# Will this change to a Trainium2 kernel pass its check?

The kernel runs 3 model parts in a row (ditl, santa, persimmon) on the 8 cores of one Trainium2 chip. It is written with Tile and Bass and kept as a source tree under src/, which a build step joins into one file. The check builds it, runs it in the instruction-level simulator with the race detector on, and compares the outputs with a reference. The source before the change passes.

## The change

~~~diff
--- a/src/common/exchange.py
+++ b/src/common/exchange.py
@@ -9,8 +9,6 @@
     Due.total[key] = Due.total.get(key, 0) + inc
     if wait:
         cc.wait_inc(cc.sems[slot], Due.total.pop(key), acquire=[acquire], acquire_for_writing=list(sources))
-def settle(cc, slot, *dst):
-    cc.wait_inc(cc.sems[slot], Due.total.pop((id(cc), slot)), acquire=list(dst))
 def gather(cc, slot, dst, src, pattern, wait=True, acquire=None):
     inc = cc.remote_dma_broadcast_einops(dst, src, remote_sem=cc.sems[slot], repeat=pattern)
     _land(cc, slot, inc, wait, dst if acquire is None else acquire)
--- a/src/santa/ffn.py
+++ b/src/santa/ffn.py
@@ -2,50 +2,29 @@
 from src.common.section import section
 from src.common.types import ACT, ADD
 from src.santa import config as cfg
-def moving(m, g, k):
-    return getattr(m, f"h2s{g}" + "ab"[k // 8])[:, :, k % 8, :]
 def gelu(env, m, s, g, n, bank, bias):
     out = getattr(m, f"hid{g}{n // 2}")[:, n % 2, :].rearrange("p (t s i) -> p s t i", t=3, s=8)
     return env.nc.scalar.activation(out, bank[:, 0:384].rearrange("p (s t i) -> p s t i", s=8, t=3), ACT.Gelu_apprx_tanh, bias=m.cols[:, bias + n : bias + n + 1])
-def up_first(env, m, bias):
-    nc, a = env.nc, env.arena
-    ws = [env.stream.get(f"b_up{j}") for j in range(4)]
-    with section(env, "b_up1", 0) as s:
-        for half in range(2):
-            for n in range(4):
-                for k in range(8 * half, 8 * half + 8):
-                    last = nc.tensor.matmul(a.bank(4 + n)[:, 0:384], ws[k // 4][:, k % 4, n * 128 : (n + 1) * 128], moving(m, 1, k), start=k == 0, stop=k == cfg.KT - 1)
-                if half:
-                    nc.scalar.wait_ge(s.pe.sem, s.pe.up(last))
-                    s.act.up(gelu(env, m, s, 1, n, a.bank(4 + n), bias))
-                    s.free(s.act, *a.banks(4 + n))
-                    if n % 2:
-                        s.free(s.act, getattr(m, f"hid1{n // 2}"))
-                if half and n == 0:
-                    nc.gpsimd.wait_ge(s.pe.sem, s.pe.n)
-        env.stream.go(nc.tensor)
-        s.free(s.pe, m.h2s1a, m.h2s1b, *ws)
-        s.free(s.act, m.cols)
 def up(env, m, g, part, bias):
-    nc, a = env.nc, env.arena
+    nc, a, h2s = env.nc, env.arena, (m.h2s0, m.h2s1)[g]
     ws = [env.stream.get(f"b_up{j}") for j in range(4)]
     with section(env, f"b_up{g}{part}", part % 2) as s:
         groups = Groups(env, s, (4, 5))
         for n in (2 * part, 2 * part + 1):
             def matmuls(bank):
                 for k in range(cfg.KT):
-                    last = nc.tensor.matmul(bank[:, 0:384], ws[k // 4][:, k % 4, n * 128 : (n + 1) * 128], moving(m, g, k), start=k == 0, stop=k == cfg.KT - 1)
+                    last = nc.tensor.matmul(bank[:, 0:384], ws[k // 4][:, k % 4, n * 128 : (n + 1) * 128], h2s[:, :, k, :], start=k == 0, stop=k == cfg.KT - 1)
                 return last
             groups.run(matmuls, (nc.scalar, s.act, lambda bank: [gelu(env, m, s, g, n, bank, bias)]))
             s.free(s.act, a.psum[4 + n % 2])
         if g == 0 and part == 3:
             nc.scalar.preload_act_table(ACT.Exp)
         env.stream.go(nc.tensor)
-        s.free(s.pe, *(getattr(m, f"h2s{g}{h}") for h in "ab"), *ws)
+        s.free(s.pe, h2s, *ws)
         s.free(s.act, getattr(m, f"hid{g}{part}"), m.cols)
 def down(env, m, g, nb, between=None):
     nc, a, hids = env.nc, env.arena, [getattr(m, f"hid{g}{i}") for i in range(4)]
-    part = (m.part0, m.part1, m.part2, m.part0)[nb] if g else (m.part0, m.part1)[nb % 2]
+    part = getattr(m, f"part{g}{nb % (4, 3)[g]}")
     ws = [env.stream.get(f"b_down{j}") for j in range(4)]
     with section(env, f"b_down{g}{nb}", nb % 2) as s:
         groups = Groups(env, s, (6, 7) if nb % 2 == 0 else (7, 6))
--- a/src/santa/layer.py
+++ b/src/santa/layer.py
@@ -39,11 +39,11 @@
     persimmon_weights.keys(env)
     warm.up(env, 16, 3)
     at = {name: env.pack_b.at[name][0] for name in env.pack_b.at}
-    with tc.collective(replica_groups=ALL, shared_outs=[env.y0_all[:, :, :], m.h2s1a[:], m.h2s1b[:]], sems=3) as cc:
+    with tc.collective(replica_groups=ALL, shared_outs=[env.y0_all[:, :, :], m.h2s1[:], m.h2s0[:]], sems=3) as cc:
         ditl.finish(env, cc, 1)
         out.run(env, m, x, (at["g_m"], at["b_m"]))
-        for slot, (dst, src) in ((0, (m.h2s1a, m.h2a)), (2, (m.h2s1b, m.h2b))):
-            exchange.gather(cc, slot, dst[:], src[:, 1], "R p k i -> S p R k i")
+        for slot, g, dst in ((0, 1, m.h2s1), (2, 0, m.h2s0)):
+            exchange.gather(cc, slot, dst[:], m.h2[:, g], "R p k i -> S p R k i")
     env.b_up = at["b_up"]
     persimmon.coefficients(env)
     persimmon.turn_keys(env)
@@ -63,16 +63,11 @@
         env.nc.sync.dma_start(out=env.outs[1][384 * g : 384 * g + 384, cols].rearrange("(r i) f -> r i f", i=48), in_=env.y1[g][nb])
 def block_1(env):
     tc, m, stream = env.tc, env.santa, env.stream
-    stream.behind(m.h2a, m.h2b)
+    stream.behind(m.h2)
     weights.down(env)
-    landing = [m.h2s0a[:], m.h2s0b[:], m.z0[:], m.z1[:], m.z2[:], m.z3[:], env.y1[1][0:2]]
-    with tc.collective(replica_groups=ALL, shared_outs=landing, sems=7) as cc:
-        ffn.up_first(env, m, env.b_up)
-        stream.pause()
-        for wait, (dst, src) in enumerate(((m.h2s0a, m.h2a), (m.h2s0b, m.h2b))):
-            exchange.gather(cc, 6, dst[:], src[:, 0], "R p k i -> S p R k i", wait=False)
-        exchange.settle(cc, 6, m.h2s0a[:], m.h2s0b[:])
-        for part in (2, 3):
+    landing = [m.z0[:], m.z1[:], m.z2[:], m.z3[:], env.y1[1][0:2]]
+    with tc.collective(replica_groups=ALL, shared_outs=landing, sems=6) as cc:
+        for part in range(4):
             ffn.up(env, m, 1, part, env.b_up)
             stream.pause()
         ditl.store(env, (0,))
--- a/src/santa/ln.py
+++ b/src/santa/ln.py
@@ -28,10 +28,9 @@
         eng.wait_ge(s.pe.sem, n)
         for k in range(8 * (b // 2) + 5 * (b % 2), 8 * (b // 2) + (5, 8)[b % 2]):
             gain, bias = (m.cols[:, i + k : i + k + 1] for i in cols)
-            out, src = (m.h2a, m.h2b)[k // 8][:, :, k % 8, :], banks[k].rearrange("p (g i) -> p g i", g=2)[:, :, 0:48]
+            out, src = m.h2[:, :, k, :], banks[k].rearrange("p (g i) -> p g i", g=2)[:, :, 0:48]
             if b % 2 == 0:
                 s.dve.up(nc.vector.tensor_scalar(out=out, in0=src, scalar1=gain, scalar2=bias, op0=MUL, op1=ADD))
             else:
                 s.act.up(nc.scalar.activation(out, src, ACT.Identity, bias=bias, scale=gain))
-        s.free((s.dve, s.act)[b % 2], (m.h2a, m.h2b)[b // 2])
 
--- a/src/santa/out.py
+++ b/src/santa/out.py
@@ -32,8 +32,8 @@
         s.free(s.pe, m.brow, *a.banks(4, 5, 6, 7))
         ln.second(env, m, s, cols, warm.pace(env, 3))
         s.free(s.pe, m.xn2, c.ident, c.ones, c.blocks, *a.banks(2))
-        s.free(s.dve, m.x1, m.xn2, m.work, m.cols, c.power3, *a.banks(0, 2))
-        s.free(s.act, m.cols, *a.banks(0, 2))
+        s.free(s.dve, m.x1, m.xn2, m.work, m.cols, m.h2, c.power3, *a.banks(0, 2))
+        s.free(s.act, m.h2, m.cols, *a.banks(0, 2))
         s.free(s.pool, c.power3, c.minus_half)
 def add_bias(env, m):
     nc, a = env.nc, env.arena
--- a/src/santa/plan.py
+++ b/src/santa/plan.py
@@ -32,13 +32,12 @@
     "mix1": ([128, 2, 384], BF16, A + 68 * KB + 512),
     "x1": ([128, 2048], F32, A + 12 * KB),
     "xn2": ([128, 2048], BF16, A + 20 * KB),
-    "h2a": ([128, 2, 8, 48], BF16, A + 24 * KB),
-    "h2b": ([128, 2, 8, 48], BF16, A + 25 * KB + 512),
-    **{f"h2s{g}{h}": ([128, 8, 8, 48], BF16, A + (52 - 12 * g + 6 * i) * KB) for g in range(2) for i, h in enumerate("ab")},
+    "h2": ([128, 2, 16, 48], BF16, A + 24 * KB),
+    "h2s1": ([128, 8, 16, 48], BF16, A + 40 * KB),
+    "h2s0": ([128, 8, 16, 48], BF16, A + 52 * KB),
     **{f"hid{g}{i}": ([128, 2, 384], BF16, A + (28 + 6 * g) * KB + 1536 * i) for g in range(2) for i in range(4)},
-    "part0": ([128, 3, 512], BF16, A + 20 * KB),
-    "part1": ([128, 3, 512], BF16, A + 23 * KB),
-    "part2": ([128, 3, 512], BF16, A),
+    **{f"part1{i}": ([128, 3, 512], BF16, A + (20, 23, 0)[i] * KB) for i in range(3)},
+    **{f"part0{i}": ([128, 3, 512], BF16, A + (52 + 3 * i) * KB) for i in range(4)},
     **{f"z{i}": ([128, 3, 512], BF16, A + (64 + 3 * i) * KB) for i in range(4)},
     **{f"y{i}": ([128, 512], BF16, A + (4 + i) * KB) for i in range(4)},
 }
~~~

## Review

The change merges the two halves of the second layer-norm output and of its gathered copies, moves the group 0 gather into the earlier collective and gives the down-projection partials of group 0 new addresses. The question is what src/santa/plan.py places around these offsets.

~~~text
$ cat -n src/santa/plan.py | sed -n '1,80p'
1	from src.common.types import BF16, F32, KB
2	A = 4 * KB
3	T = A + 196 * KB
4	TABLE = {
5	    "wf": ([128, 8, 512], BF16, A + 44 * KB),
6	    "ga": ([128, 2, 2, 8], BF16, A + 58 * KB + 512),
7	    "ga32": ([128, 2, 2, 8], F32, A + 58 * KB + 576),
8	    "fold": ([128, 2, 256], F32, A + 59 * KB),
9	    "rows": ([44, 128], BF16, A + 96 * KB),
10	    "cols": ([128, 44], F32, T + 6688),
11	    "bias": ([128, 4], F32, T + 6880),
12	    "work": ([128, 64], F32, A + 8 * KB),
13	    "brow": ([128, 1024], BF16, A),
14	    "xn": ([128, 1024], BF16, A + 6 * KB),
15	    "xt": ([128, 2, 8, 48], BF16, A + 40 * KB),
16	    "xs0": ([128, 8, 8, 48], BF16, A + 12 * KB),
17	    "xs1": ([128, 8, 8, 48], BF16, A + 18 * KB),
18	    "kv": ([128, 2, 96], BF16, A + 42 * KB),
19	    "kvs": ([128, 8, 2, 96], BF16, A + 64 * KB),
20	    "q": ([128, 2, 768], BF16, A + 28 * KB),
21	    "kt": ([128, 768], BF16, A + 31 * KB),
22	    "vt": ([128, 768], BF16, A + 32 * KB + 512),
23	    "v": ([128, 6, 128], BF16, A + 34 * KB),
24	    "mixes": ([128, 8, 2, 128], BF16, A + 36 * KB),
25	    "p": ([128, 3, 768], BF16, A + 18 * KB),
26	    "pt": ([128, 2, 768], BF16, A + 24 * KB),
27	    "mixq": ([128, 2, 128], BF16, A + 52 * KB),
28	    "nm": ([128, 12], F32, A + 52 * KB + 512),
29	    "sums": ([128, 12], F32, A + 52 * KB + 576),
30	    "rec": ([128, 12], F32, A + 52 * KB + 640),
31	    "mix0": ([128, 2, 384], BF16, A + 67 * KB),
32	    "mix1": ([128, 2, 384], BF16, A + 68 * KB + 512),
33	    "x1": ([128, 2048], F32, A + 12 * KB),
34	    "xn2": ([128, 2048], BF16, A + 20 * KB),
35	    "h2a": ([128, 2, 8, 48], BF16, A + 24 * KB),
36	    "h2b": ([128, 2, 8, 48], BF16, A + 25 * KB + 512),
37	    **{f"h2s{g}{h}": ([128, 8, 8, 48], BF16, A + (52 - 12 * g + 6 * i) * KB) for g in range(2) for i, h in enumerate("ab")},
38	    **{f"hid{g}{i}": ([128, 2, 384], BF16, A + (28 + 6 * g) * KB + 1536 * i) for g in range(2) for i in range(4)},
39	    "part0": ([128, 3, 512], BF16, A + 20 * KB),
40	    "part1": ([128, 3, 512], BF16, A + 23 * KB),
41	    "part2": ([128, 3, 512], BF16, A),
42	    **{f"z{i}": ([128, 3, 512], BF16, A + (64 + 3 * i) * KB) for i in range(4)},
43	    **{f"y{i}": ([128, 512], BF16, A + (4 + i) * KB) for i in range(4)},
44	}
~~~

plan.py keeps the old names at fixed offsets from A; h2s0 in the change spans A+52 KB to A+64 KB, the bytes of the new part00 to part03. The question is in what order src/santa/layer.py runs the up and down steps and which collectives stand around them.

~~~text
$ cat -n src/santa/layer.py | sed -n '1,80p'
1	from src.common import exchange, warm
2	from src.common.types import ALL
3	from src.ditl import layer as ditl
4	from src.persimmon import layer as persimmon
5	from src.persimmon import weights as persimmon_weights
6	from src.santa import attention, ffn, fold, ln, out, plan, qkv, weights
7	def load(env):
8	    env.santa = env.arena.table("b", plan.TABLE)
9	    env.pack_b = fold.load(env, env.santa)
10	    env.nc.vector.memset(env.santa.mixes[:], 0.0)
11	def early(env):
12	    nc, m = env.nc, env.santa
13	    env.pack_b.turn(nc, env.arena.bank(3), env.consts.ident)
14	    fold.bias(env, m)
15	    weights.out(env, range(4))
16	def attention_half(env):
17	    tc, m, x = env.tc, env.santa, env.ditl.y
18	    with tc.collective(replica_groups=ALL, shared_outs=[m.xs0[:], m.xs1[:], m.kvs[:], m.mixes[:]], sems=4) as cc:
19	        warm.up(env, 2, 7)
20	        ln.first(env, m, x)
21	        exchange.gather(cc, 0, m.xs1[:], m.xt[:, 1], "R p k i -> S p R k i")
22	        env.pack_b.out(env.nc, m.cols[:], "b_q", "b_m")
23	        fold.bias_out(env, m)
24	        qkv.keys_values(env, m)
25	        exchange.gather(cc, 1, m.kvs[:], m.kv[:], "R p k t -> S p R k t")
26	        exchange.gather(cc, 2, m.xs0[:], m.xt[:, 0], "R p k i -> S p R k i")
27	        out.load(env, m)
28	        persimmon.load(env)
29	        env.stream.behind(m.xt, m.kv)
30	        weights.out(env, range(4, 8))
31	        weights.up(env, (0, 1))
32	        warm.up(env, 24, 3)
33	        qkv.later(env, m)
34	        attention.run(env, m)
35	        for g, mix in ((1, m.mix1), (0, m.mix0)):
36	            exchange.scatter(cc, 3, m.mixes[:, :, :, 64 * g : 64 * g + 48], mix[:], "R p h (S i) -> S p R h i", wait=g == 0, acquire=m.mixes[:])
37	    env.stream.behind(m.mix0, m.mix1)
38	    weights.up(env, (2, 3))
39	    persimmon_weights.keys(env)
40	    warm.up(env, 16, 3)
41	    at = {name: env.pack_b.at[name][0] for name in env.pack_b.at}
42	    with tc.collective(replica_groups=ALL, shared_outs=[env.y0_all[:, :, :], m.h2s1a[:], m.h2s1b[:]], sems=3) as cc:
43	        ditl.finish(env, cc, 1)
44	        out.run(env, m, x, (at["g_m"], at["b_m"]))
45	        for slot, (dst, src) in ((0, (m.h2s1a, m.h2a)), (2, (m.h2s1b, m.h2b))):
46	            exchange.gather(cc, slot, dst[:], src[:, 1], "R p k i -> S p R k i")
47	    env.b_up = at["b_up"]
48	    persimmon.coefficients(env)
49	    persimmon.turn_keys(env)
50	    out.add_bias(env, m)
51	    warm.up(env, 4, 3)
52	def down(env, cc, slot, g, nb, between=None):
53	    m = env.santa
54	    part = ffn.down(env, m, g, nb, between)
55	    exchange.scatter(cc, slot, getattr(m, f"z{nb}")[:], part[:], "R (S i) t f -> S (R i) t f", i=16)
56	def add_up(env, cc, slot, g, nb, which):
57	    m, dst = env.santa, env.y1[g][nb]
58	    y = ffn.add_up(env, m, g, nb, which, env.persimmon.work if g else None)
59	    exchange.to_core_0(env, cc, slot, [dst[r] for r in range(8)], y, dst)
60	def store(env, g, nb):
61	    cols = slice(nb * 512, (nb + 1) * 512)
62	    with exchange.on_core_0(env):
63	        env.nc.sync.dma_start(out=env.outs[1][384 * g : 384 * g + 384, cols].rearrange("(r i) f -> r i f", i=48), in_=env.y1[g][nb])
64	def block_1(env):
65	    tc, m, stream = env.tc, env.santa, env.stream
66	    stream.behind(m.h2a, m.h2b)
67	    weights.down(env)
68	    landing = [m.h2s0a[:], m.h2s0b[:], m.z0[:], m.z1[:], m.z2[:], m.z3[:], env.y1[1][0:2]]
69	    with tc.collective(replica_groups=ALL, shared_outs=landing, sems=7) as cc:
70	        ffn.up_first(env, m, env.b_up)
71	        stream.pause()
72	        for wait, (dst, src) in enumerate(((m.h2s0a, m.h2a), (m.h2s0b, m.h2b))):
73	            exchange.gather(cc, 6, dst[:], src[:, 0], "R p k i -> S p R k i", wait=False)
74	        exchange.settle(cc, 6, m.h2s0a[:], m.h2s0b[:])
75	        for part in (2, 3):
76	            ffn.up(env, m, 1, part, env.b_up)
77	            stream.pause()
78	        ditl.store(env, (0,))
79	        for nb in range(4):
80	            down(env, cc, nb, 1, nb)
~~~

The order also needs the down step itself. This part of src/santa/ffn.py is read to see which engines write part and the hid tiles, and when they are freed.

~~~text
$ cat -n src/santa/ffn.py | sed -n '1,80p'
1	from src.common.groups import Groups
2	from src.common.section import section
3	from src.common.types import ACT, ADD
4	from src.santa import config as cfg
5	def moving(m, g, k):
6	    return getattr(m, f"h2s{g}" + "ab"[k // 8])[:, :, k % 8, :]
7	def gelu(env, m, s, g, n, bank, bias):
8	    out = getattr(m, f"hid{g}{n // 2}")[:, n % 2, :].rearrange("p (t s i) -> p s t i", t=3, s=8)
9	    return env.nc.scalar.activation(out, bank[:, 0:384].rearrange("p (s t i) -> p s t i", s=8, t=3), ACT.Gelu_apprx_tanh, bias=m.cols[:, bias + n : bias + n + 1])
10	def up_first(env, m, bias):
11	    nc, a = env.nc, env.arena
12	    ws = [env.stream.get(f"b_up{j}") for j in range(4)]
13	    with section(env, "b_up1", 0) as s:
14	        for half in range(2):
15	            for n in range(4):
16	                for k in range(8 * half, 8 * half + 8):
17	                    last = nc.tensor.matmul(a.bank(4 + n)[:, 0:384], ws[k // 4][:, k % 4, n * 128 : (n + 1) * 128], moving(m, 1, k), start=k == 0, stop=k == cfg.KT - 1)
18	                if half:
19	                    nc.scalar.wait_ge(s.pe.sem, s.pe.up(last))
20	                    s.act.up(gelu(env, m, s, 1, n, a.bank(4 + n), bias))
21	                    s.free(s.act, *a.banks(4 + n))
22	                    if n % 2:
23	                        s.free(s.act, getattr(m, f"hid1{n // 2}"))
24	                if half and n == 0:
25	                    nc.gpsimd.wait_ge(s.pe.sem, s.pe.n)
26	        env.stream.go(nc.tensor)
27	        s.free(s.pe, m.h2s1a, m.h2s1b, *ws)
28	        s.free(s.act, m.cols)
29	def up(env, m, g, part, bias):
30	    nc, a = env.nc, env.arena
31	    ws = [env.stream.get(f"b_up{j}") for j in range(4)]
32	    with section(env, f"b_up{g}{part}", part % 2) as s:
33	        groups = Groups(env, s, (4, 5))
34	        for n in (2 * part, 2 * part + 1):
35	            def matmuls(bank):
36	                for k in range(cfg.KT):
37	                    last = nc.tensor.matmul(bank[:, 0:384], ws[k // 4][:, k % 4, n * 128 : (n + 1) * 128], moving(m, g, k), start=k == 0, stop=k == cfg.KT - 1)
38	                return last
39	            groups.run(matmuls, (nc.scalar, s.act, lambda bank: [gelu(env, m, s, g, n, bank, bias)]))
40	            s.free(s.act, a.psum[4 + n % 2])
41	        if g == 0 and part == 3:
42	            nc.scalar.preload_act_table(ACT.Exp)
43	        env.stream.go(nc.tensor)
44	        s.free(s.pe, *(getattr(m, f"h2s{g}{h}") for h in "ab"), *ws)
45	        s.free(s.act, getattr(m, f"hid{g}{part}"), m.cols)
46	def down(env, m, g, nb, between=None):
47	    nc, a, hids = env.nc, env.arena, [getattr(m, f"hid{g}{i}") for i in range(4)]
48	    part = (m.part0, m.part1, m.part2, m.part0)[nb] if g else (m.part0, m.part1)[nb % 2]
49	    ws = [env.stream.get(f"b_down{j}") for j in range(4)]
50	    with section(env, f"b_down{g}{nb}", nb % 2) as s:
51	        groups = Groups(env, s, (6, 7) if nb % 2 == 0 else (7, 6))
52	        for t in range(3):
53	            def matmuls(bank):
54	                for k in range(cfg.HID):
55	                    last = nc.tensor.matmul(bank, hids[k // 2][:, k % 2, t * 128 : (t + 1) * 128], ws[k // 2][:, k % 2, nb * 512 : (nb + 1) * 512], start=k == 0, stop=k == cfg.HID - 1)
56	                return last
57	            groups.run(matmuls, (nc.scalar, s.act, lambda bank: [nc.scalar.copy(part[:, t, :], bank)]))
58	            if between and t == 0:
59	                between(s)
60	            s.free(s.act, a.psum[groups.banks[t % 2]])
61	        env.stream.go(nc.tensor)
62	        s.free(s.pe, *hids, *ws)
63	        s.free(s.act, part)
64	    return part
65	def add_up(env, m, g, nb, which, stats=None):
66	    nc, a, fold, rows = env.nc, env.arena, env.consts.fold, slice(64 * g, 64 * g + 48)
67	    z, ps, cols = getattr(m, f"z{nb}"), env.arena.bank(4 + nb % 2), slice(nb * 512, (nb + 1) * 512)
68	    y = getattr(m, f"y{nb}")
69	    with section(env, f"b_sum{g}{nb}", which) as s:
70	        for t in range(3):
71	            last = nc.tensor.matmul(ps[rows], fold[:, t, :], z[:, t, :], start=t == 0, stop=t == 2)
72	        if g == 0 and nb == 3:
73	            env.stream.go(nc.tensor)
74	        nc.vector.wait_ge(s.pe.sem, s.pe.up(last))
75	        n = s.dve.up(nc.vector.tensor_tensor(out=y[rows], in0=ps[rows], in1=m.x1[rows, cols], op=ADD))
76	        if stats is not None:
77	            nc.vector.wait_ge(s.dve.sem, n)
78	            s.dve.up(nc.vector.bn_stats(out=stats[rows, 6 * nb : 6 * nb + 6], in_=y[rows]))
79	            s.free(s.dve, stats)
80	        s.free(s.pe, z, fold)
~~~

In layer.py the old block has one up_first and two up parts for group 1; the change has four up parts, each with a stream.go and a stream.pause. The question is where the stream class and every go, pause and behind stand in src/.

~~~text
$ grep -rnE 'stream\.(go|pause|behind)|def (go|pause|behind)|class Stream|h2a|h2b|h2s|up_first|settle' src
src/ditl/layer.py:47:        env.stream.behind(m.xt)
src/ditl/layer.py:66:    env.stream.behind(m.mix0, m.mix1)
src/common/stream.py:6:class Stream:
src/common/stream.py:12:    def behind(self, *sources):
src/common/stream.py:17:    def pause(self):
src/common/stream.py:22:    def go(self, engine):
src/common/exchange.py:12:def settle(cc, slot, *dst):
src/santa/layer.py:29:        env.stream.behind(m.xt, m.kv)
src/santa/layer.py:37:    env.stream.behind(m.mix0, m.mix1)
src/santa/layer.py:42:    with tc.collective(replica_groups=ALL, shared_outs=[env.y0_all[:, :, :], m.h2s1a[:], m.h2s1b[:]], sems=3) as cc:
src/santa/layer.py:45:        for slot, (dst, src) in ((0, (m.h2s1a, m.h2a)), (2, (m.h2s1b, m.h2b))):
src/santa/layer.py:66:    stream.behind(m.h2a, m.h2b)
src/santa/layer.py:68:    landing = [m.h2s0a[:], m.h2s0b[:], m.z0[:], m.z1[:], m.z2[:], m.z3[:], env.y1[1][0:2]]
src/santa/layer.py:70:        ffn.up_first(env, m, env.b_up)
src/santa/layer.py:71:        stream.pause()
src/santa/layer.py:72:        for wait, (dst, src) in enumerate(((m.h2s0a, m.h2a), (m.h2s0b, m.h2b))):
src/santa/layer.py:74:        exchange.settle(cc, 6, m.h2s0a[:], m.h2s0b[:])
src/santa/layer.py:77:            stream.pause()
src/santa/layer.py:81:            stream.pause()
src/santa/layer.py:92:        stream.pause()
src/santa/layer.py:96:        stream.pause()
src/santa/layer.py:100:        stream.pause()
src/santa/layer.py:104:        stream.pause()
src/santa/layer.py:109:        stream.pause()
src/santa/layer.py:113:        stream.pause()
src/santa/layer.py:119:        stream.pause()
src/santa/layer.py:126:        stream.pause()
src/santa/layer.py:131:        stream.pause()
src/santa/plan.py:35:    "h2a": ([128, 2, 8, 48], BF16, A + 24 * KB),
src/santa/plan.py:36:    "h2b": ([128, 2, 8, 48], BF16, A + 25 * KB + 512),
src/santa/plan.py:37:    **{f"h2s{g}{h}": ([128, 8, 8, 48], BF16, A + (52 - 12 * g + 6 * i) * KB) for g in range(2) for i, h in enumerate("ab")},
src/santa/ln.py:31:            out, src = (m.h2a, m.h2b)[k // 8][:, :, k % 8, :], banks[k].rearrange("p (g i) -> p g i", g=2)[:, :, 0:48]
src/santa/ln.py:36:        s.free((s.dve, s.act)[b % 2], (m.h2a, m.h2b)[b // 2])
src/santa/ffn.py:6:    return getattr(m, f"h2s{g}" + "ab"[k // 8])[:, :, k % 8, :]
src/santa/ffn.py:10:def up_first(env, m, bias):
src/santa/ffn.py:26:        env.stream.go(nc.tensor)
src/santa/ffn.py:27:        s.free(s.pe, m.h2s1a, m.h2s1b, *ws)
src/santa/ffn.py:43:        env.stream.go(nc.tensor)
src/santa/ffn.py:44:        s.free(s.pe, *(getattr(m, f"h2s{g}{h}") for h in "ab"), *ws)
src/santa/ffn.py:61:        env.stream.go(nc.tensor)
(41 lines in all)
~~~

The question is which up and down calls follow in the rest of the block, in which order, and which collectives and slots they use. Lines 76 to 130 of src/santa/layer.py are read; the file goes on after them, with a pause at line 131.

~~~text
$ cat -n src/santa/layer.py | sed -n '76,130p'
76	            ffn.up(env, m, 1, part, env.b_up)
77	            stream.pause()
78	        ditl.store(env, (0,))
79	        for nb in range(4):
80	            down(env, cc, nb, 1, nb)
81	            stream.pause()
82	            if nb == 0:
83	                ditl.store(env, (2,))
84	            else:
85	                persimmon.load_projection(env, nb - 1)
86	            if nb > 1:
87	                add_up(env, cc, 2 + nb, 1, nb - 2, nb % 2)
88	def block_0(env):
89	    tc, m, c, stream = env.tc, env.santa, env.persimmon, env.stream
90	    with tc.collective(replica_groups=ALL, shared_outs=[c.hs[:], c.xr[:], env.y1[1][2:4], m.z0[:], m.z1[:]], sems=6) as cc:
91	        ffn.up(env, m, 0, 0, env.b_up)
92	        stream.pause()
93	        ditl.store(env, (1, 3))
94	        add_up(env, cc, 1, 1, 2, 1)
95	        ffn.up(env, m, 0, 1, env.b_up)
96	        stream.pause()
97	        persimmon.load_values(env, (0,))
98	        add_up(env, cc, 2, 1, 3, 0)
99	        ffn.up(env, m, 0, 2, env.b_up)
100	        stream.pause()
101	        persimmon.norm(env)
102	        persimmon.share(env, cc, 0, 5)
103	        ffn.up(env, m, 0, 3, env.b_up)
104	        stream.pause()
105	        persimmon.project(env)
106	        persimmon.load_values(env, (1, 2))
107	        persimmon.rotate(env)
108	        down(env, cc, 3, 0, 0)
109	        stream.pause()
110	        persimmon.load_output(env)
111	        store(env, 1, 0)
112	        down(env, cc, 4, 0, 1)
113	        stream.pause()
114	        store(env, 1, 1)
115	        store(env, 1, 2)
116	        persimmon.score(env)
117	    with tc.collective(replica_groups=ALL, shared_outs=[c.mixes[:], c.ys[:], m.z2[:], m.z3[:], env.y1[0][:, :, :, :]], sems=8) as cc:
118	        down(env, cc, 2, 0, 2, persimmon.exponents(env))
119	        stream.pause()
120	        store(env, 1, 3)
121	        persimmon.weigh(env)
122	        persimmon.mix(env, cc, 0)
123	        add_up(env, cc, 4, 0, 0, 0)
124	        store(env, 0, 0)
125	        down(env, cc, 3, 0, 3)
126	        stream.pause()
127	        add_up(env, cc, 5, 0, 1, 1)
128	        persimmon.output(env, cc, 1)
129	        add_up(env, cc, 6, 0, 2, 0)
130	        add_up(env, cc, 7, 0, 3, 1)
~~~

Those lines gave the order: four up parts in group 0, as the change also has them in group 1, then down, with a pause after each; stream lives in src/common/stream.py. The stream class decides whether the new number of go calls still matches the pause calls. The whole of the file is read to see what each one counts and waits for.

~~~text
$ cat -n src/common/stream.py | sed -n '1,60p'
1	from src.common.types import BF16, KB
2	SLOT = 8 * KB
3	SLOTS = 12
4	RING = 104 * KB
5	CACHE = 80 * KB
6	class Stream:
7	    def __init__(self, env):
8	        self.env, self.loads = env, {}
9	        self.sems = [env.tc.alloc_semaphore(f"slot{i}") for i in range(SLOTS + 3)]
10	        self.gate, self.held = env.tc.alloc_semaphore("gate"), 0
11	        self.paused = env.tc.alloc_semaphore("paused")
12	    def behind(self, *sources):
13	        sp = self.env.nc.sync
14	        with self.env.tc.tile_critical(name="behind", done={(self.paused, 1): [t[:] for t in sources]}):
15	            sp.clobber_nop([sp.lower_ap(t[:]) for t in sources])
16	            sp.nop().then_inc(self.paused, 1)
17	    def pause(self):
18	        self.held += 1
19	        with self.env.tc.tile_critical(name="pause", done={(self.paused, 1): []}):
20	            self.env.nc.sync.wait_ge(self.gate, self.held)
21	            self.env.nc.sync.nop().then_inc(self.paused, 1)
22	    def go(self, engine):
23	        engine.nop().then_inc(self.gate, 1)
24	    def load(self, name, shape, srcs, slot):
25	        at = RING + slot * SLOT if slot < SLOTS else CACHE + (slot - SLOTS) * SLOT
26	        t = self.env.arena.place(f"w_{name}", shape, BF16, at)
27	        parts, done, sem = srcs(t), {}, self.sems[slot]
28	        with self.env.tc.tile_critical(name=f"load_{name}", done=done):
29	            for view, src in parts:
30	                self.env.nc.sync.dma_start(out=view, in_=src).then_inc(sem, 16)
31	            done[(sem, 16 * len(parts))] = [t[:]]
32	        self.loads[name] = t
33	        return t
34	    def get(self, name):
35	        return self.loads[name]
~~~

stream.py keeps one cumulative gate counter, raised on the tensor queue and awaited on the sync queue. Placement calls outside the plan tables could also hold bytes of the moved tiles. The question is which lines of src/ place tiles or make y1 and y0_all.

~~~text
$ grep -rnE '\.place\(|\.table\(|y1 =|y1\b.*=|y0_all =|y0_all\b.*=' src
src/ditl/layer.py:26:    m = env.ditl = env.arena.table("a", plan.TABLE)
src/common/arena.py:21:            setattr(out, name, self.place(f"{layer}_{name}", shape, dtype, at))
src/common/stream.py:26:        t = self.env.arena.place(f"w_{name}", shape, BF16, at)
src/common/consts.py:24:    nc, c = env.nc, env.arena.table("const", TABLE)
src/common/env.py:8:        self.y0_all = self.nc.dram_tensor("y0_all", [8, 128, 1024], BF16)
src/common/env.py:9:        self.y1 = [self.nc.dram_tensor(f"y1_{g}", [4, 8, 48, 512], BF16) for g in range(2)]
src/santa/layer.py:8:    env.santa = env.arena.table("b", plan.TABLE)
src/santa/layer.py:42:    with tc.collective(replica_groups=ALL, shared_outs=[env.y0_all[:, :, :], m.h2s1a[:], m.h2s1b[:]], sems=3) as cc:
src/santa/layer.py:90:    with tc.collective(replica_groups=ALL, shared_outs=[c.hs[:], c.xr[:], env.y1[1][2:4], m.z0[:], m.z1[:]], sems=6) as cc:
src/santa/layer.py:117:    with tc.collective(replica_groups=ALL, shared_outs=[c.mixes[:], c.ys[:], m.z2[:], m.z3[:], env.y1[0][:, :, :, :]], sems=8) as cc:
src/persimmon/layer.py:5:    m = env.persimmon = env.arena.table("c", plan.TABLE)
src/persimmon/layer.py:33:    turns.place(env, m)
~~~

The tiles of the persimmon table, placed at src/persimmon/layer.py line 5, are still open, so the question is what the whole of src/persimmon/plan.py places in A+0 to A+64 KB.

~~~text
$ cat -n src/persimmon/plan.py | sed -n '1,60p'
1	from src.common.types import BF16, F32, KB
2	A = 4 * KB
3	T = A + 196 * KB
4	TABLE = {
5	    "xn": ([128, 2048], BF16, A + 34 * KB),
6	    "h": ([128, 16, 48], BF16, A + 38 * KB),
7	    "hs": ([128, 16, 48], BF16, A + 40 * KB),
8	    "t": ([128, 768], F32, A),
9	    "qkv": ([48, 2, 4, 64], F32, A),
10	    "qd": ([48, 4, 2, 64], BF16, A + 3 * KB),
11	    "v": ([48, 4, 64], BF16, A + 39 * KB + 512),
12	    "rot": ([48, 2, 4, 64], F32, A + 26 * KB),
13	    "t2": ([48, 2, 4, 64], F32, A + 10 * KB),
14	    "sel": ([128, 192, 8], F32, A + 40 * KB),
15	    "px": ([128, 24, 9, 8], BF16, A + 46 * KB),
16	    "rec": ([128, 192], F32, A + 50 * KB),
17	    "u": ([128, 192], BF16, A + 51 * KB),
18	    "vp": ([64, 192], F32, A + 34 * KB),
19	    "mixes": ([128, 8, 2, 48], BF16, A + 36 * KB + 512),
20	    "ys": ([48, 8, 256], BF16, A),
21	    "bias": ([48, 3, 256], BF16, T),
22	    "base": ([48, 256], F32, T + 1536),
23	    "xr": ([48, 256], BF16, T + 2560),
24	    "bo": ([48, 256], BF16, T + 3072),
25	    "y": ([48, 256], BF16, T + 2560),
26	    "qm": ([128, 24, 2, 8], BF16, T + 4096),
27	    "s9": ([128, 24, 9], F32, T + 4864),
28	    "p9": ([128, 24, 9], BF16, T + 5728),
29	    "e9": ([128, 24, 9], F32, A + 34 * KB + 768),
30	    "small": ([128, 4, 32], F32, A + 35 * KB + 608),
31	    "mix": ([128, 2, 48], BF16, A + 9 * KB + 256),
32	    "gb": ([128, 2, 16], BF16, A + 9 * KB + 448),
33	    "gains": ([48, 2, 64], BF16, A + 9 * KB + 512),
34	    "angle": ([48, 2, 16], BF16, A + 9 * KB + 768),
35	    "cf": ([48, 2, 64], F32, T + 3584),
36	    "sf": ([48, 2, 32], F32, A + 8 * KB + 512),
37	    "work": ([128, 32], F32, A + 8 * KB + 768),
38	    "power": ([128, 2], F32, T + 6912 + 128),
39	    "ss": ([48, 24], F32, A + 9 * KB),
40	    "newc": ([48, 2, 4, 16], F32, T + 6176),
41	}
~~~

The write of h2 lies in the second layer norm, where the change removes the frees per half and lets out.py free h2 on two engines. The question is who writes h2 and after which waits.

~~~text
$ cat -n src/santa/ln.py | sed -n '1,50p'
1	from src.common import norm, warm
2	from src.common.section import section
3	from src.common.types import ACT, ADD, BF16, MUL
4	from src.santa import config as cfg
5	def halves(ap):
6	    return ap.rearrange("p k (g i) -> p g k i", g=2)[:, :, :, 0:48]
7	def first(env, m, x):
8	    nc, c, a = env.nc, env.consts, env.arena
9	    with section(env, "b_ln1") as s:
10	        ready = norm.normalise(nc, s, m.xn[:], norm.chunks(x), m.work, 3, cfg.EPS, c.minus_half, c.power2, idle=warm.pace(env, 7))[-1]
11	        banks = norm.places(env, 0, 8)
12	        one, two = norm.turn(nc, s, banks, [m.xn[:, k:1024:8] for k in range(8)], c.ident[:], [ready] * 2)
13	        for i, (eng, up, n, lo, hi, copy) in enumerate(((nc.vector, s.dve, one, 0, 5, nc.vector.tensor_copy), (nc.scalar, s.act, two, 5, 8, nc.scalar.copy))):
14	            eng.wait_ge(s.pe.sem, n)
15	            src = halves(a.bank(i).bitcast(BF16)[:, 0 : (hi - lo) * 128].rearrange("p (k t) -> p k t", k=hi - lo))
16	            up.up(copy(m.xt[:, :, lo:hi, :], src))
17	        nc.scalar.preload_act_table(ACT.Exp)
18	        s.free(s.dve, x, m.xn, m.work, m.xt, c.power2, *a.banks(0))
19	        s.free(s.act, m.xt, *a.banks(0))
20	        s.free(s.pe, c.ident, m.xn, c.ones, c.blocks, *a.banks(7))
21	        s.free(s.pool, c.power2, c.minus_half)
22	def second(env, m, s, cols, idle):
23	    nc, c, a = env.nc, env.consts, env.arena
24	    ready = norm.normalise(nc, s, m.xn2[:], norm.chunks(m.x1), m.work, 5, cfg.EPS, c.minus_half, c.power3, idle=idle)
25	    banks = norm.places(env, 0, 16)
26	    for b, n in enumerate(norm.turn(nc, s, banks, [m.xn2[:, k * 128 : (k + 1) * 128] for k in range(16)], c.ident[:], ready)):
27	        eng = (nc.vector, nc.scalar)[b % 2]
28	        eng.wait_ge(s.pe.sem, n)
29	        for k in range(8 * (b // 2) + 5 * (b % 2), 8 * (b // 2) + (5, 8)[b % 2]):
30	            gain, bias = (m.cols[:, i + k : i + k + 1] for i in cols)
31	            out, src = (m.h2a, m.h2b)[k // 8][:, :, k % 8, :], banks[k].rearrange("p (g i) -> p g i", g=2)[:, :, 0:48]
32	            if b % 2 == 0:
33	                s.dve.up(nc.vector.tensor_scalar(out=out, in0=src, scalar1=gain, scalar2=bias, op0=MUL, op1=ADD))
34	            else:
35	                s.act.up(nc.scalar.activation(out, src, ACT.Identity, bias=bias, scale=gain))
36	        s.free((s.dve, s.act)[b % 2], (m.h2a, m.h2b)[b // 2])
~~~

The free calls decide which semaphore guards a tile with two writing engines. The question is how section collects the frees into done.

~~~text
$ cat -n src/common/section.py | sed -n '1,70p'
1	from contextlib import contextmanager
2	ENGINES = ("pe", "act", "dve", "pool", "sp")
3	class Count:
4	    def __init__(self, sem):
5	        self.sem, self.n = sem, 0
6	    def up(self, inst, by=1):
7	        inst.then_inc(self.sem, by)
8	        self.n += by
9	        return self.n
10	class Section:
11	    def __init__(self, sems, done):
12	        self.done = done
13	        for name, sem in zip(ENGINES, sems):
14	            setattr(self, name, Count(sem))
15	    def free(self, count, *tensors, at=None):
16	        self.done.setdefault((count.sem, count.n if at is None else at), []).extend(t[:] for t in tensors)
17	@contextmanager
18	def section(env, name, which=0):
19	    done = {}
20	    s = Section(env.sems[which], done)
21	    with env.tc.tile_critical(name=name, done=done):
22	        yield s
23	        for e in ENGINES:
24	            c = getattr(s, e)
25	            if c.n:
26	                done.setdefault((c.sem, c.n), [])
~~~

The gathers take a slot, a destination and a source, and the change removes settle. The question is how src/common/exchange.py waits and which tiles it acquires for reading and writing.

~~~text
$ cat -n src/common/exchange.py | sed -n '1,60p'
1	from contextlib import contextmanager
2	from concourse import mybir
3	from concourse.replica_groups import get_cc_xor_peer_info
4	from src.common.types import CORES
5	class Due:
6	    total = {}
7	def _land(cc, slot, inc, wait, acquire, sources=()):
8	    key = (id(cc), slot)
9	    Due.total[key] = Due.total.get(key, 0) + inc
10	    if wait:
11	        cc.wait_inc(cc.sems[slot], Due.total.pop(key), acquire=[acquire], acquire_for_writing=list(sources))
12	def settle(cc, slot, *dst):
13	    cc.wait_inc(cc.sems[slot], Due.total.pop((id(cc), slot)), acquire=list(dst))
14	def gather(cc, slot, dst, src, pattern, wait=True, acquire=None):
15	    inc = cc.remote_dma_broadcast_einops(dst, src, remote_sem=cc.sems[slot], repeat=pattern)
16	    _land(cc, slot, inc, wait, dst if acquire is None else acquire)
17	def scatter(cc, slot, dst, src, pattern, wait=True, acquire=None, **sizes):
18	    inc = cc.remote_dma_broadcast_einops(dst, src, remote_sem=cc.sems[slot], rearrange=pattern, sizes=sizes or None)
19	    _land(cc, slot, inc, wait, dst if acquire is None else acquire)
20	def to_core_0(env, cc, slot, dst, src, whole):
21	    for arm in env.tc.SwitchCoreId([mybir.EngineType.Pool], n=128):
22	        rank = arm.logical % CORES
23	        peers = [get_cc_xor_peer_info(arm.logical - rank + r, r, node_id_4=arm.node_id_4) for r in range(CORES)]
24	        to = peers[rank]
25	        cc.remote_dma(dst[rank], src, remote_sem=cc.sems[slot], pid=to.peer_pid, routing_id=to.peer_routing_id, dma_engine_mask=to.peer_dma_mask)
26	        if rank == 0:
27	            cc.wait_inc(cc.sems[slot], sum(p.peer_dma_mask.bit_count() for p in peers), acquire=[whole])
28	def from_core_7(env, cc, slot, dst, src):
29	    for arm in env.tc.SwitchCoreId([mybir.EngineType.Pool], n=128):
30	        rank = arm.logical % CORES
31	        peers = [get_cc_xor_peer_info(arm.logical - rank + 7, 7 ^ r, node_id_4=arm.node_id_4) for r in range(CORES)]
32	        for r, to in enumerate(peers if rank == 7 else ()):
33	            cc.remote_dma(dst, src(r), remote_sem=cc.sems[slot], pid=to.peer_pid, routing_id=to.peer_routing_id, dma_engine_mask=to.peer_dma_mask)
34	        cc.wait_inc(cc.sems[slot], peers[rank].peer_dma_mask.bit_count(), acquire=[dst])
35	@contextmanager
36	def on_core_0(env):
37	    with env.tc.If(env.pid == 0):
38	        yield
~~~

The printed table gives persimmon no tile in A+52 to A+64 KB, and exchange.py waits per slot. The question is what the users of the santa tiles at A+52 KB are.

~~~text
$ grep -rnE 'def place|turns\.|m\.(mixq|nm|sums|rec|fold|ga|ga32|wf)\b|santa\.(wf|fold|ga)|getattr\(m,|getattr\(env|part[01]\b' src
src/ditl/layer.py:34:        exchange.gather(cc, 0, m.z0[:], m.part0[:], "R i f -> S R (i f)")
src/ditl/layer.py:53:        exchange.gather(cc, 3, m.z1[:], m.part1[:], "R i f -> S R (i f)")
src/ditl/plan.py:16:    "part0": ([16, 128], BF16, A + 9 * KB + 288),
src/ditl/plan.py:17:    "part1": ([32, 128], BF16, A + 9 * KB + 544),
src/ditl/mod.py:21:    rows = (m.part0, m.part1)[part]
src/ditl/attention.py:37:        rec = m.rec[:, index, :]
src/ditl/attention.py:40:        s.dve.up(nc.vector.tensor_tensor(out=m.mixq[:, 4 * g : 4 * g + 4, lo : lo + 64], in0=out[:, :, 0:64],
src/ditl/attention.py:46:            last = nc.tensor.transpose(t[:, i * 128 : (i + 1) * 128], m.mixq[:, 4 * g + i, :], c.ident[:])
src/ditl/attention.py:81:        s.free(s.pe, m.q, m.k, m.v, m.pt, m.mw, m.mixq, c.ident, c.ones, c.blocks, *env.arena.banks(*range(8)))
src/ditl/attention.py:82:        s.free(s.dve, m.q, m.mw, m.mx, m.rec, m.mixq, c.blocks, *env.arena.banks(6, 7))
src/ditl/ffn.py:7:    return [getattr(m, f"hid{i}") for i in range(4)]
src/ditl/qkv.py:25:                s.dve.up(nc.vector.tensor_scalar(out=m.wf[:, :, k, :], in0=w[:, :, k, :], scalar1=scale, scalar2=None, op0=MUL))
src/ditl/qkv.py:27:                s.act.up(nc.scalar.activation(m.wf[:, :, k, :], w[:, :, k, :], ACT.Copy, scale=scale))
src/ditl/qkv.py:41:        s.free(s.dve, w, m.sh, m.cols, m.bm1, m.wf, m.qkb, m.vrow, *a.banks(6))
src/ditl/qkv.py:42:        s.free(s.act, w, m.cols, m.wf)
src/ditl/qkv.py:49:            last = nc.tensor.matmul(ps, m.wf[:, i, k, :], self.xs[:, :, k, :], start=k == 0, stop=k == 7)
src/ditl/qkv.py:67:                    last = nc.tensor.matmul(ps[64 * r : 64 * r + 64, 128 * j : 128 * j + 128], self.xs[:, 2 * j + r, k, :], m.wf[:, V, k, :], start=False, stop=k == 7, skip_group_check=True)
src/ditl/qkv.py:72:    s.free(s.pe, m.wf, xs, m.vrow, env.consts.ones, *env.arena.banks(*banks))
src/ditl/qkv.py:93:    s.free(s.pe, m.wf, m.xs1)
src/common/norm.py:20:def places(env, first, n):
src/common/arena.py:12:    def place(self, name, shape, dtype, at):
src/santa/layer.py:55:    exchange.scatter(cc, slot, getattr(m, f"z{nb}")[:], part[:], "R (S i) t f -> S (R i) t f", i=16)
src/santa/plan.py:39:    "part0": ([128, 3, 512], BF16, A + 20 * KB),
src/santa/plan.py:40:    "part1": ([128, 3, 512], BF16, A + 23 * KB),
src/santa/fold.py:8:        nc.sync.dma_start(out=m.ga[:, i], in_=env.ins[name][:].rearrange("(h p k) -> p h k", p=128, k=8))
src/santa/fold.py:16:        s.dve.up(nc.vector.tensor_copy(m.ga32[:], m.ga[:]))
src/santa/fold.py:23:                n = s.dve.up(nc.vector.tensor_scalar_mul(view(m.fold[:, i, :]), w2, m.ga32[:, 0, 1, k : k + 1]))
src/santa/fold.py:25:                s.dve.up(nc.vector.scalar_tensor_tensor(out=view(m.wf[:, k, 256 * i : 256 * i + 256]), in0=w1, scalar=m.ga32[:, 0, 0, k : k + 1], in1=view(m.fold[:, i, :]), op0=MUL, op1=ADD))
src/santa/fold.py:26:        s.free(s.dve, m.ga, m.ga32, m.fold, m.wf, wkv, wq)
src/santa/fold.py:34:                    last = nc.tensor.matmul(ps[:, i : i + 1], w, m.ga[:, 1, h, k : k + 1], start=h + k == 0, stop=h * k == 7)
src/santa/fold.py:36:        s.free(s.pe, wkv, wq, m.ga, *env.arena.banks(6))
src/santa/attention.py:23:        self.maxed[i] = s.dve.up(nc.vector.tensor_reduce(out=m.nm[:, i : i + 1], in_=flat, axis=AX, op=MAX, negate=True))
src/santa/attention.py:26:        self.weighed[i] = s.act.up(nc.scalar.activation(m.p[:, i % 3, :n], flat, ACT.Exp, bias=m.nm[:, i : i + 1], accum_out=m.sums[:, i : i + 1]))
src/santa/attention.py:36:        s.dve.up(nc.vector.reciprocal(m.rec[:, i : i + 1], m.sums[:, i : i + 1]))
src/santa/attention.py:50:        self.normed[i] = s.act.up(nc.scalar.activation(m.mixq[:, i % 2, :], bank, ACT.Copy, scale=m.rec[:, i : i + 1]))
src/santa/attention.py:55:        self.back[i] = s.pe.up(nc.tensor.transpose(bank, m.mixq[:, i % 2, :], c.ident[:]))
src/santa/attention.py:71:        s.free(s.pe, m.q, m.kt, m.v, m.p, m.pt, m.mixq, c.ident, c.causal_t)
src/santa/attention.py:72:        s.free(s.dve, m.v, m.sums, m.rec, m.pt, *banks(6, 7))
src/santa/attention.py:75:        s.free(s.act, m.p, m.nm, m.sums, m.rec, m.mixq)
src/santa/ffn.py:6:    return getattr(m, f"h2s{g}" + "ab"[k // 8])[:, :, k % 8, :]
(62 lines in all)
~~~

Left unread are the limits inside the broadcast and the ditl table. The question is whether the check accepts the changed kernel.

## Verdict

1. Change: halves of h2 and its copies merge; h2s0 is gathered in the earlier collective; up runs four parts; group 0 gets part00 to part03.
2. Bytes: h2s0 takes 8*16*48*2 = 12 KB, A+52 to A+64 KB. mixq, nm, sums, rec, fold and ga lie there (plan.py 6-8, 27-30), freed in attention.py 71-75 and fold.py 26, 36. No persimmon tile lies there. Four partials of 3 KB fill the same bytes; the first down of group 0 (layer.py 108) follows up part 3 (103), which frees h2s0 on the tensor engine.
3. h2: the vector and scalar engines write it; the frees move from ln.py 36 to out.py at their final counts. part11 covers A+23 to A+26 KB over h2, as a later write after both sends; Tile's tracking likely orders it.
4. Counts: slots 0 and 2 each carry one gather, slot 1 belongs to finish (layer.py 43). Without slot 6, block_1 uses slots 0 to 5, so sems=6 fits.
5. Queues: block_1 goes from seven go and pause pairs to eight (its up steps from three to four), in the same order; stream.py 17-23 stays balanced. Group parts alternate sections.
6. Open: size limits of the broadcast, unread. Rows of 1536 bytes are likely fine, as scatter already sends 3 KB per partition. The overlap in step 2 weighs most and comes out ordered.

Forecast: passes.

## The check

~~~text
tile_stack_ditl_santa_persimmon.py: 50 modules, 1859 lines
Relative error of output 0 in the simulator: 2.409e-03
Relative error of output 1 in the simulator: 4.772e-03
Relative error of output 2 in the simulator: 5.056e-03
1 passed
~~~

## What the pass rests on

The kernel passed, so the shared bytes at A+52 KB came out ordered; the passing lines do not show why. h2s0 now fills these bytes throughout block_1, and the partials of group 1 stay outside them. The question is whether the check fails, and with which message, once one partial of group 1 lies inside.

The early gather makes h2s0 live in A+52 to A+64 KB from the second collective of santa's attention_half until the last up part of group 0. Its safety rests on the buffer choice that of the partials only those of group 0 use these bytes, while those of group 1 stay at A+20, A+23 and A+0 KB. With part10 at A+52 KB, the down step of group 1 writes 3 KB, the two first 1536-byte rows of h2s0, in proper order but before group 0 reads them. The first up part of group 0 should then read bytes last written through part10: a bad read.

~~~diff
--- a/src/santa/plan.py
+++ b/src/santa/plan.py
@@ -36,7 +36,7 @@
     "h2s1": ([128, 8, 16, 48], BF16, A + 40 * KB),
     "h2s0": ([128, 8, 16, 48], BF16, A + 52 * KB),
     **{f"hid{g}{i}": ([128, 2, 384], BF16, A + (28 + 6 * g) * KB + 1536 * i) for g in range(2) for i in range(4)},
-    **{f"part1{i}": ([128, 3, 512], BF16, A + (20, 23, 0)[i] * KB) for i in range(3)},
+    **{f"part1{i}": ([128, 3, 512], BF16, A + (52, 23, 0)[i] * KB) for i in range(3)},
     **{f"part0{i}": ([128, 3, 512], BF16, A + (52 + 3 * i) * KB) for i in range(4)},
     **{f"z{i}": ([128, 3, 512], BF16, A + (64 + 3 * i) * KB) for i in range(4)},
     **{f"y{i}": ([128, 512], BF16, A + (4 + i) * KB) for i in range(4)},
~~~

The build should succeed; the simulator should likely stop at the matmul of ffn.up in group 0, part 0, saying that its read of b_h2s0 is potentially conflicting with b_part10. No RaceCondition and no deadlock is expected.

~~~text
tile_stack_ditl_santa_persimmon.py: 50 modules, 1859 lines
E   concourse.bass_interp.WorkerFailure: Worker process crashed during simulation: 1 (exit code 1), 2 (exit code 1), 3 (exit code 1), 4 (exit code 1), 5 (exit code 1), 6 (exit code 1), 7 (exit code 1), 8 (exit code 1)
E   Worker 1 raised RuntimeError: Attempt to read data for sbuf tensor timed_kernel/b_h2s0_1358 (id: 123) accessed memory that's potentially conflicting with
E     - timed_kernel/b_part10_1367 (debug: Some(OpDebugInfo(OpDebugInfoData { op_name: None, tensorizer_id: None, filename: Some("tile_stack_ditl_santa_persimmon.py"), lineno: Some(36), bass_funcname: Some("common_arena__Arena.place"), kernel_name: Some("test_tile_stack_ditl_santa_persimmon:timed_kernel"), 
E    [len(self.mem_ids) = 214]
E   caused by RuntimeError: in instruction I-3905: OpDebugInfo(OpDebugInfoData { op_name: None, tensorizer_id: None, filename: Some("tile_stack_ditl_santa_persimmon.py"), lineno: Some(1521), bass_funcname: Some("santa_ffn__up.<locals>.matmuls"), kernel_name: Some("test_tile_stack_ditl_santa_persimmon:timed_kernel"), 
E   (The other workers' errors are in this exception's `raised`, and on stderr.)
1 failed
~~~

## Why

In the passing kernel, src/santa/layer.py gathers h2s0 in the second collective of attention_half, and src/santa/plan.py places it at A+52 to A+64 KB. block_1 writes the group 1 partials at A+20, A+23 and A+0 KB, outside these bytes; part00 to part03 lie inside, but block_0 calls the first group 0 down after up part 3. With only part10 moved to A+52 KB, the run failed: a matmul in ffn.up read b_h2s0 from memory potentially conflicting with b_part10. That bears out the placement of part10; the runs do not isolate the reuse by part00 to part03, the merged h2, the arrival waits or the gate count. The kernel held with the group 1 partials outside the bytes of the gathered group 0 input, and failed with one inside, written before group 0 read it.

Read before the verdict: src/santa/plan.py:1-80, src/santa/layer.py:1-80, src/santa/ffn.py:1-80, src/santa/layer.py:76-130, src/common/stream.py:1-60, src/persimmon/plan.py:1-60, src/santa/ln.py:1-50, src/common/section.py:1-70, src/common/exchange.py:1-60.
